# Will this change to a Trainium2 kernel pass its check?

The kernel runs 3 model parts in a row (internlm, longf, tinymoe) on the 8 cores of one Trainium2 chip. It is written with Tile and Bass and kept as a source tree under src/, which a build step joins into one file. The check builds it, runs it in the instruction-level simulator with the race detector on, and compares the outputs with a reference. The source before the change passes.

## The change

~~~diff
--- a/src/internlm/attend.py
+++ b/src/internlm/attend.py
@@ -1,5 +1,5 @@
 from src.common import softmax
-from src.internlm.config import GROUP, TILES
+from src.internlm.config import FIRST, GROUP, TILES
 def where(k, u):
     i, g = u // GROUP, u % GROUP
     if i < TILES - 1:
@@ -32,5 +32,9 @@
     softmax.mix_pe(k, u, k.bank[7][:, 0:128], [k.t.v[:, j] for j in range(i + 1)], [(k.s.ve, i + 1), (k.s.me, u)])
 def mixed_dve(k, u):
     i, g = u // GROUP, u % GROUP
-    softmax.mixed(k, u, k.bank[7][:, 0:128], k.t.mine[:, i, 128 * g : 128 * g + 128], k.nc.vector)
+    mix, mine = k.bank[7][:, 0:128], k.t.mine[:, i]
+    if i == 0:
+        softmax.mixed(k, u, mix.rearrange("e (q t) -> e q t", t=FIRST), mine.rearrange("e (q h t) -> e h q t", h=GROUP, t=FIRST)[:, g], k.nc.vector)
+    else:
+        softmax.mixed(k, u, mix, mine[:, 128 * g : 128 * g + 128], k.nc.vector)
 
--- a/src/internlm/config.py
+++ b/src/internlm/config.py
@@ -5,12 +5,11 @@
 SCALE = 0.088388348
 UNITS = TILES * GROUP
 FIRST = 32
-OWN = FIRST + 128
 RANGES = ((0, 384), (768, 640))
 BLOCKS = 8
-STEPS = ((0, 3, 0), (3, 6, 1), (6, 8, 1))
+STEPS = ((0, 3, 0), (3, 7, 1), (7, 8, 1))
 MIX0_IN, MIX1_IN = 8 * 2, 4 * 8 + 4 * 4
-MIX_OUT = 8 * 2 + 2 * 2 * 8 + 2 * 2 * 4
+MIX0_OUT, MIX1_OUT = 8 * 2, 2 * 2 * 8 + 2 * 2 * 4
 def block(ap, b):
     return ap[:, 0:384].rearrange("p (q b) -> p b q", b=3)[:, b] if b < 3 else ap[:, 128 * b : 128 * b + 128]
 def tile_of(rank):
--- a/src/internlm/deliver.py
+++ b/src/internlm/deliver.py
@@ -1,9 +1,10 @@
 from src.common.exchange import send
 from src.common.routes import CORES, EIGHT, IDS, rank, to_any
-from src.internlm.config import BLOCKS, FIRST, MIX_OUT, columns_of, tile_of
+from src.internlm.config import BLOCKS, FIRST, MIX1_OUT, columns_of, tile_of
+from src.internlm.gather import sent_first
 def pe(k):
     pe, t, s = k.nc.tensor, k.t, k.s
-    pe.wait_ge(s.ys, 4)
+    pe.wait_ge(s.ys, 3)
     pe.wait_ge(s.ge, 2)
     for src, bank, n in ((t.yT, 2, 128), (t.yT0, 3, FIRST)):
         for b in range(BLOCKS):
@@ -11,7 +12,8 @@
         last.then_inc(s.nt, 1)
 def act(k):
     a, t, s = k.nc.scalar, k.t, k.s
-    a.wait_ge(s.x1s, MIX_OUT)
+    a.wait_ge(s.x1s, MIX1_OUT)
+    sent_first(k, a)
     for n, (dst, bank, rows) in enumerate(((t.yn, 2, 128), (t.yn0, 3, FIRST))):
         a.wait_ge(s.nt, n + 1)
         src = k.bank16[bank][0:rows]
--- a/src/internlm/gather.py
+++ b/src/internlm/gather.py
@@ -1,21 +1,22 @@
 from src.common.exchange import send_all
 from src.common.routes import IDS, NEAR, order, rank
-from src.internlm.config import FIRST, GROUP, MIX_OUT, OWN, tile_of
+from src.internlm.config import FIRST, GROUP, MIX0_OUT, MIX1_OUT, tile_of
 def pool(k, i):
     g, t, s = k.nc.gpsimd, k.t, k.s
     for arm in g.switch_core_id(n=IDS):
         g.wait_ge(s.me, GROUP * (i + 1))
-        to, moves = t.mixT[:, rank(arm)], {}
-        for peer in order(rank(arm)):
-            if i == 0:
-                lo = FIRST * (tile_of(peer) - 1)
-                moves[peer] = [(to[:, h, 0:FIRST], t.mine[:, 0, 128 * h + lo : 128 * h + lo + FIRST], 0) for h in range(GROUP)]
-            elif i == tile_of(peer):
-                moves[peer] = [(to[:, h, FIRST:OWN], t.mine[:, i, 128 * h : 128 * h + 128], 0) for h in range(GROUP)]
-        if i:
-            send_all(g, arm, moves, s.x1r1, s.x1s)
-        else:
-            send_all(g, arm, moves, s.x1r0, s.x1s, NEAR, 16)
+        me = rank(arm)
+        to = t.mixT[:, me].rearrange("e h t -> e (h t)")
+        send_all(g, arm, {peer: [(to, t.mine[:, i], 0)] for peer in order(me) if i == tile_of(peer)}, s.x1r1, s.x1s)
+def first_pool(k):
+    g, t, s = k.nc.gpsimd, k.t, k.s
+    for arm in g.switch_core_id(n=IDS):
+        g.wait_ge(s.me, GROUP)
+        me = rank(arm)
+        to, mine = t.mixT0[:, me].rearrange("e h t -> e (h t)"), t.mine[:, 0].rearrange("e (q n) -> e q n", n=GROUP * FIRST)
+        send_all(g, arm, {peer: [(to, mine[:, tile_of(peer) - 1], 0)] for peer in order(me)}, s.x1r0, s.x1s0, NEAR, 8)
 def sent_pool(k):
-    k.nc.gpsimd.wait_ge(k.s.x1s, MIX_OUT)
+    k.nc.gpsimd.wait_ge(k.s.x1s, MIX1_OUT)
+def sent_first(k, engine):
+    engine.wait_ge(k.s.x1s0, MIX0_OUT)
 
--- a/src/internlm/output.py
+++ b/src/internlm/output.py
@@ -1,8 +1,10 @@
 from src.common.matmul import accumulate
-from src.internlm.config import CHUNKS, FIRST, MIX0_IN, MIX1_IN, OWN, STEPS, UNITS, block
+from src.internlm.config import BLOCKS, CHUNKS, FIRST, MIX0_IN, MIX1_IN, STEPS, UNITS, block
 def blocks(k, n):
     lo, hi, bank = STEPS[n]
-    return k.bank[bank][:, 0 : OWN * (hi - lo)].rearrange("p (b t) -> p b t", t=OWN)
+    return k.bank[bank][:, 0 : 128 * (hi - lo)].rearrange("p (b t) -> p b t", t=128)
+def first_blocks(k):
+    return k.bank[STEPS[2][2]][:, 128 : 128 + FIRST * BLOCKS].rearrange("p (b t) -> p b t", t=FIRST)
 def begin_pe(k, n):
     pe, t, s, y, (lo, hi, _) = k.nc.tensor, k.t, k.s, blocks(k, n), STEPS[n]
     if n == 0:
@@ -12,25 +14,30 @@
         k.stream.wait(pe, "wo_rest")
         pe.wait_ge(s.te, UNITS)
     else:
-        pe.wait_ge(s.ys, 3)
+        pe.wait_ge(s.ys, 2)
     for b in range(lo, hi):
-        pe.matmul(y[:, b - lo, 0:FIRST], block(t.xo0, b), t.ident[0:FIRST, 0:FIRST], start=b == lo, stop=False, skip_group_check=True)
-    for b in range(lo, hi):
-        pe.matmul(y[:, b - lo, FIRST:OWN], block(t.xo, b), t.ident, start=False, stop=False, skip_group_check=True)
+        pe.matmul(y[:, b - lo], block(t.xo, b), t.ident, start=b == lo, stop=False, skip_group_check=True)
     if n == 0:
-        pe.wait_ge(s.x1r0, MIX0_IN)
         pe.wait_ge(s.x1r1, MIX1_IN)
 def block_pe(k, n, b, first=0, end=CHUNKS):
     t, (lo, hi, _) = k.t, STEPS[n]
     pairs = ((block(t.wo[:, c], b), t.mixT[:, c // 2, c % 2]) for c in range(first, end))
     last = accumulate(k.nc.tensor, blocks(k, n)[:, b - lo], pairs, new=False, done=end == CHUNKS)
-    if b == hi - 1 and end == CHUNKS:
+    if n < 2 and b == hi - 1 and end == CHUNKS:
         last.then_inc(k.s.oo, 1)
+def first_pe(k):
+    pe, t, y = k.nc.tensor, k.t, first_blocks(k)
+    for b in range(BLOCKS):
+        pe.matmul(y[:, b], block(t.xo0, b), t.ident[0:FIRST, 0:FIRST], start=False, stop=False, skip_group_check=True)
+    pe.wait_ge(k.s.x1r0, MIX0_IN)
+    for b in range(BLOCKS):
+        last = accumulate(pe, y[:, b], ((block(t.wo[:, c], b), t.mixT0[:, c // 2, c % 2]) for c in range(CHUNKS)), new=False)
+    last.then_inc(k.s.oo, 1)
 def dve(k, n):
-    dve, t, y, (lo, hi, _) = k.nc.vector, k.t, blocks(k, n), STEPS[n]
+    dve, t, (lo, hi, _) = k.nc.vector, k.t, STEPS[n]
     dve.wait_ge(k.s.oo, n + 1)
-    own = dve.tensor_copy(t.yT[:, lo:hi], y[:, :, FIRST:OWN])
-    if n == 0:
-        own.then_inc(k.s.ys, 1)
-    dve.tensor_copy(t.yT0[:, lo:hi], y[:, :, 0:FIRST]).then_inc(k.s.ys, 1)
+    last = dve.tensor_copy(t.yT[:, lo:hi], blocks(k, n))
+    if n == 2:
+        last = dve.tensor_copy(t.yT0, first_blocks(k))
+    last.then_inc(k.s.ys, 1)
 
--- a/src/internlm/plan.py
+++ b/src/internlm/plan.py
@@ -11,11 +11,11 @@
     "yT": (R1 + 36992, (128, 8, 128), BF), "yT0": (R1 + 39040, (128, 8, 32), BF), "yn": (R1 + 39552, (128, 1024), BF), "yn0": (R1 + 30336, (32, 1024), BF),
     "junk": (R4, (128, 2048), BF),
     "x": (A, (128, 5, 2048), BF), "wq": (A + 20480, (128, 16, 256), BF), "wk": (A + 28672, (128, 16, 128), BF), "wv": (A + 32768, (128, 16, 128), BF),
-    "wo": (B, (128, 16, 1024), BF), "mixT": (B + 32768, (128, 8, 2, 160), BF),
+    "wo": (B, (128, 16, 1024), BF), "mixT": (B + 32768, (128, 8, 2, 128), BF), "mixT0": (B + 36864, (128, 8, 2, 32), BF),
 }
 LOCAL = "idl con sq tx xe acc rp ra ve kt ke sc mx ex rc nm pt te pv me oo ys nt nv".split()
 REMOTE = ["x1r0", "x1r1", "y0r"]
-SENT = ["x1s", "y0s"]
+SENT = ["x1s", "x1s0", "y0s"]
 def load(k):
     t, ins, load = k.t, k.ins, k.stream.load
     rows = lambda i: (t.x[:, i], ins["internlm_x"][128 * i : 128 * i + 128, :])
--- a/src/longf/attend.py
+++ b/src/longf/attend.py
@@ -11,7 +11,7 @@
     if u == FIRST_UNIT:
         free = [(k.s.ld, 2), (k.s.la, 2), (k.s.con, RANKED)]
     else:
-        free = {1: [], 2: [(k.s.ys, 2)]}.get(u - FIRST_UNIT, [(k.s.ex, u - 2)])
+        free = {1: [], 2: [(k.s.ys, 1)]}.get(u - FIRST_UNIT, [(k.s.ex, u - 2)])
     if u == FIRST_UNIT + HEADS:
         free = [*free, (k.s.x2h, HALO)]
     rows, b = slice(64 * (h % 2), 64 * (h % 2) + 64), h // 2
--- a/src/longf/handover.py
+++ b/src/longf/handover.py
@@ -23,6 +23,8 @@
         g.tensor_copy(t.lown, t.lx[:, l, :, :, lo : lo + 64]).then_inc(s.xl, 1)
 def out_sp(k):
     k.nc.sync.wait_ge(k.s.x2s, X_OUT)
+    k.nc.sync.wait_ge(k.s.x2r0, X_IN)
+    k.nc.sync.wait_ge(k.s.x2r1, X_IN)
 def halo_out_sp(k):
     k.nc.sync.wait_ge(k.s.x2hs, HALO)
 def sent_pool(k):
--- a/src/longf/mlp.py
+++ b/src/longf/mlp.py
@@ -50,7 +50,7 @@
     if q == 0:
         if tile == 0:
             pe.wait_ge(s.xf, 1)
-            pe.wait_ge(s.ys, 4)
+            pe.wait_ge(s.ys, 3)
             pe.wait_ge(s.gp, 3)
             k.stream.wait(pe, "bdown", "wd")
         for lo, hi in parts:
--- a/src/order/attention.py
+++ b/src/order/attention.py
@@ -11,6 +11,7 @@
     plan.load_rest(k)
     lplan.load_small(k)
     mplan.load_small(k)
+    mplan.load_pieces(k, 1, 2)
     k.here = k.nc.sync.partition_id() == 0
 def pe(k):
     warm.ones_pe(k, 8, 6)
@@ -141,7 +142,6 @@
         project.sums(k, 0, half, k.nc.gpsimd)
     for half in range(2):
         project.sums(k, 1, half, k.nc.gpsimd)
-    gather.pool(k, 0)
     for half in range(2):
         project.sums(k, 2, half, k.nc.gpsimd)
     gather.pool(k, 1)
--- a/src/order/longf.py
+++ b/src/order/longf.py
@@ -1,33 +1,34 @@
 from src.common import warm
+from src.internlm import gather
 from src.internlm import output as first
 from src.longf import attend, handover, plan, project, scatter
 from src.tinymoe import plan as mplan
 def sp(k):
     handover.out_sp(k)
-    mplan.load_pieces(k, 1, 3)
+    mplan.load_pieces(k, 2, 3)
     plan.load_output(k)
     mplan.load_pieces(k, 3, 4)
     plan.load_up(k)
 def pe(k):
     first.begin_pe(k, 1)
-    for b in (3, 4, 5):
+    for b in (3, 4, 5, 6):
         first.block_pe(k, 1, b)
-    warm.pe(k, 14, 6)
+    warm.pe(k, 10, 6)
     for n in range(2):
         project.pe(k, n)
     for u in (10, 11, 12):
         attend.scores_pe(k, u)
     first.begin_pe(k, 2)
     attend.turn_pe(k, 10)
-    first.block_pe(k, 2, 6, 0, 8)
+    first.block_pe(k, 2, 7, 0, 4)
     attend.turn_pe(k, 11)
     attend.mix_pe(k, 10)
-    first.block_pe(k, 2, 6, 8, 16)
+    first.block_pe(k, 2, 7, 4, 8)
     attend.turn_pe(k, 12)
     attend.mix_pe(k, 11)
-    first.block_pe(k, 2, 7, 0, 8)
+    first.block_pe(k, 2, 7, 8, 12)
     attend.mix_pe(k, 12)
-    first.block_pe(k, 2, 7, 8, 16)
+    first.block_pe(k, 2, 7, 12, 16)
     for u in (13, 14, 15):
         attend.scores_pe(k, u)
     attend.turn_pe(k, 13)
@@ -50,6 +51,7 @@
 def pool(k):
     handover.sent_pool(k)
     handover.halo_pool(k)
+    gather.first_pool(k)
     scatter.pool(k)
 PROGRAMS = (sp, pool, pe, act, dve)
 
--- a/src/order/mlp.py
+++ b/src/order/mlp.py
@@ -15,8 +15,8 @@
     enter.sent_sp(k)
 def pe(k):
     gates.pe(k)
+    first.first_pe(k)
     output.begin_pe(k)
-    warm.pe(k, 12, 6)
     output.pe(k)
     warm.pe(k, 3, 6)
     output.pair_pe(k)
~~~

## Review

The change splits the first-tile mix exchange into its own tile mixT0, moves it later, and moves the piece load earlier. Which files make up src/ and how are they named?

~~~text
$ wc -l src/*
    1 src/NAME
  206 src/build.py
   32 src/common/arena.py
   41 src/common/consts.py
   30 src/common/exchange.py
   28 src/common/layernorm.py
    5 src/common/matmul.py
    6 src/common/root.py
   26 src/common/routes.py
   51 src/common/softmax.py
   24 src/common/stream.py
    6 src/common/types.py
    9 src/common/warm.py
   35 src/internlm/attend.py
   20 src/internlm/config.py
   38 src/internlm/deliver.py
   20 src/internlm/gather.py
   22 src/internlm/heads.py
   13 src/internlm/norm.py
   35 src/internlm/output.py
   54 src/internlm/plan.py
   44 src/internlm/project.py
   23 src/internlm/turn.py
   37 src/longf/attend.py
   16 src/longf/config.py
   41 src/longf/finish.py
   29 src/longf/handover.py
   63 src/longf/mlp.py
   37 src/longf/output.py
   31 src/longf/parts.py
   41 src/longf/plan.py
   37 src/longf/project.py
   14 src/longf/scatter.py
   47 src/main.py
  156 src/order/attention.py
   37 src/order/experts.py
   54 src/order/longf.py
   72 src/order/mlp.py
   10 src/schedule.py
   12 src/tinymoe/config.py
   30 src/tinymoe/down.py
   64 src/tinymoe/enter.py
   39 src/tinymoe/experts.py
   22 src/tinymoe/gates.py
   44 src/tinymoe/plan.py
   48 src/tinymoe/reduce.py
 1750 total
~~~

The listing showed src/internlm/plan.py with 54 lines, which the change edits for mixT and mixT0. Which offsets and which load order does that plan set for the tiles of the first phase?

~~~text
$ cat -n src/internlm/plan.py | sed -n '1,54p'
1	from src.common.arena import A, B, R1, R4
2	from src.common.routes import IDS, rank
3	from src.common.types import BF, F32
4	from src.internlm.config import CHUNKS, FIRST, TILES, columns_of, tile_of
5	PLACES = {
6	    "gain": (R1, (128, 16), BF), "cs": (R1 + 32, (128, 2, 5, 64), BF), "ssq": (R1 + 1312, (128, 8), F32), "rms": (R1 + 1344, (128, 8), F32),
7	    "lnv": (R1 + 1376, (128, 8), F32), "stat": (R1 + 1408, (128, 16, 4), F32), "rot": (R1 + 1664, (128, 2, 4, 3, 64), F32),
8	    "qk": (R1 + 7808, (128, 2, 3, 128), BF), "qkT": (R1 + 9344, (128, 3, 640), BF), "v": (R1 + 13184, (128, 5, 128), BF), "hT": (R1 + 14464, (128, 2, 16, 128), BF),
9	    "p": (R1 + 22656, (128, 2, 640), BF), "pn": (R1 + 25216, (128, 2, 640), BF), "pT": (R1 + 27776, (128, 2, 640), BF),
10	    "mine": (R1 + 30336, (128, 5, 256), BF), "xo": (R1 + 32896, (128, 1024), BF), "xo0": (R1 + 34944, (32, 1024), BF),
11	    "yT": (R1 + 36992, (128, 8, 128), BF), "yT0": (R1 + 39040, (128, 8, 32), BF), "yn": (R1 + 39552, (128, 1024), BF), "yn0": (R1 + 30336, (32, 1024), BF),
12	    "junk": (R4, (128, 2048), BF),
13	    "x": (A, (128, 5, 2048), BF), "wq": (A + 20480, (128, 16, 256), BF), "wk": (A + 28672, (128, 16, 128), BF), "wv": (A + 32768, (128, 16, 128), BF),
14	    "wo": (B, (128, 16, 1024), BF), "mixT": (B + 32768, (128, 8, 2, 160), BF),
15	}
16	LOCAL = "idl con sq tx xe acc rp ra ve kt ke sc mx ex rc nm pt te pv me oo ys nt nv".split()
17	REMOTE = ["x1r0", "x1r1", "y0r"]
18	SENT = ["x1s", "y0s"]
19	def load(k):
20	    t, ins, load = k.t, k.ins, k.stream.load
21	    rows = lambda i: (t.x[:, i], ins["internlm_x"][128 * i : 128 * i + 128, :])
22	    by_chunk = lambda n: ins["internlm_" + n].rearrange("(p c) n -> p c n", c=CHUNKS)
23	    half = lambda dst, n, h: (dst[:, 8 * h : 8 * h + 8], by_chunk(n)[:, 8 * h : 8 * h + 8])
24	    by_tile = lambda n: ins["internlm_" + n].rearrange("(i p) e -> p i e", p=128)
25	    load("x0", rows(0))
26	    load("gain", (t.gain, ins["internlm_g_a"].rearrange("(p c) -> p c", c=CHUNKS)))
27	    numbers = {w: k.stream.book(w, 2) for w in ("wk", "wv")}
28	    for h in range(2):
29	        for w in ("wk", "wv"):
30	            k.stream.start(numbers[w][h], *half(getattr(t, w), "w_" + w[1], h))
31	        if h == 0:
32	            load("x1", rows(1))
33	    load("wq", half(t.wq, "w_q", 0), half(t.wq, "w_q", 1))
34	    load("x2", rows(2))
35	    load("turn", (t.cs[:, 0], by_tile("cos")), (t.cs[:, 1], by_tile("sin")))
36	    for i in range(3, TILES):
37	        load(f"x{i}", rows(i))
38	def load_output(k):
39	    t, x, w = k.t, k.ins["internlm_x"], k.ins["internlm_w_o"].rearrange("(c p) n -> p c n", p=128)
40	    numbers = k.stream.book("xo", 4), k.stream.book("wo_first", 4)
41	    for arm in k.nc.sync.switch_core_id(n=IDS):
42	        me = rank(arm)
43	        rows = [(t.xo, 128 * tile_of(me), 128), (t.xo0, FIRST * (tile_of(me) - 1), FIRST)]
44	        own = [(dst[:, to : to + n], x[r : r + m, lo : lo + n]) for dst, r, m in rows for lo, to, n in columns_of(me)]
45	        lo, to, n = columns_of(me)[0]
46	        first = [(t.wo[:, c : c + 4, to : to + n], w[:, c : c + 4, lo : lo + n]) for c in range(0, CHUNKS, 4)]
47	        for j, part in zip((*numbers[0], *numbers[1]), (*own, *first)):
48	            k.stream.start(j, *part)
49	def load_rest(k):
50	    w, numbers = k.ins["internlm_w_o"].rearrange("(c p) n -> p c n", p=128), k.stream.book("wo_rest", 8)
51	    for arm in k.nc.sync.switch_core_id(n=IDS):
52	        lo, to, n = columns_of(rank(arm))[1]
53	        for j, (c, a) in zip(numbers, ((c, a) for c in range(0, CHUNKS, 4) for a in (0, n // 2))):
54	            k.stream.start(j, k.t.wo[:, c : c + 4, to + a : to + a + n // 2], w[:, c : c + 4, lo + a : lo + a + n // 2])
~~~

The plan showed yn0 over mine at R1+30336, and wo in region B, which first_pe of the change reads later than before. What does the second phase run on each engine in src/order/longf.py?

~~~text
$ cat -n src/order/longf.py | sed -n '1,54p'
1	from src.common import warm
2	from src.internlm import output as first
3	from src.longf import attend, handover, plan, project, scatter
4	from src.tinymoe import plan as mplan
5	def sp(k):
6	    handover.out_sp(k)
7	    mplan.load_pieces(k, 1, 3)
8	    plan.load_output(k)
9	    mplan.load_pieces(k, 3, 4)
10	    plan.load_up(k)
11	def pe(k):
12	    first.begin_pe(k, 1)
13	    for b in (3, 4, 5):
14	        first.block_pe(k, 1, b)
15	    warm.pe(k, 14, 6)
16	    for n in range(2):
17	        project.pe(k, n)
18	    for u in (10, 11, 12):
19	        attend.scores_pe(k, u)
20	    first.begin_pe(k, 2)
21	    attend.turn_pe(k, 10)
22	    first.block_pe(k, 2, 6, 0, 8)
23	    attend.turn_pe(k, 11)
24	    attend.mix_pe(k, 10)
25	    first.block_pe(k, 2, 6, 8, 16)
26	    attend.turn_pe(k, 12)
27	    attend.mix_pe(k, 11)
28	    first.block_pe(k, 2, 7, 0, 8)
29	    attend.mix_pe(k, 12)
30	    first.block_pe(k, 2, 7, 8, 16)
31	    for u in (13, 14, 15):
32	        attend.scores_pe(k, u)
33	    attend.turn_pe(k, 13)
34	    for u in (14, 15):
35	        attend.turn_pe(k, u)
36	        attend.mix_pe(k, u - 1)
37	    attend.mix_pe(k, 15)
38	def act(k):
39	    for n in range(2):
40	        project.act(k, n)
41	    for step, u in zip("xxtxttxxtxtt", (10, 11, 10, 12, 11, 12, 13, 14, 13, 15, 14, 15)):
42	        (attend.exp_act if step == "x" else attend.turned_act)(k, u)
43	def dve(k):
44	    first.dve(k, 1)
45	    for n in range(2):
46	        project.dve(k, n)
47	    steps = {"m": attend.max_dve, "w": attend.weigh_dve, "o": attend.mixed_dve}
48	    for step, u in zip("mmwmwowoommwmwowoo", (10, 11, 10, 12, 11, 10, 12, 11, 12, 13, 14, 13, 15, 14, 13, 15, 14, 15)):
49	        steps[step](k, u)
50	def pool(k):
51	    handover.sent_pool(k)
52	    handover.halo_pool(k)
53	    scatter.pool(k)
54	PROGRAMS = (sp, pool, pe, act, dve)
~~~

The change places first_pe in src/order/mlp.py between gates.pe and output.begin_pe, so that file gives its neighbours. What is the order of every engine in that phase?

~~~text
$ cat -n src/order/mlp.py | sed -n '1,72p'
1	from src.common import warm
2	from src.internlm import deliver
3	from src.internlm import output as first
4	from src.longf import finish, mlp, output, parts, plan, scatter
5	from src.tinymoe import enter, gates
6	from src.tinymoe import plan as mplan
7	def sp(k):
8	    scatter.out_sp(k)
9	    plan.load_down(k)
10	    mplan.load_pieces(k, 4, 5)
11	    mlp.out_sp(k)
12	    mplan.load_pieces(k, 5, 7)
13	    parts.out_sp(k)
14	    mplan.load_pieces(k, 7, 8)
15	    enter.sent_sp(k)
16	def pe(k):
17	    gates.pe(k)
18	    output.begin_pe(k)
19	    warm.pe(k, 12, 6)
20	    output.pe(k)
21	    warm.pe(k, 3, 6)
22	    output.pair_pe(k)
23	    warm.pe(k, 7, 6)
24	    mlp.turn_pe(k)
25	    warm.pe(k, 26, 6)
26	    for q in range(3):
27	        mlp.up_pe(k, q)
28	    for tile in range(2):
29	        for q in range(3):
30	            mlp.down_pe(k, tile, q)
31	    deliver.pe(k)
32	    warm.pe(k, 16, 5)
33	    finish.pe(k)
34	    for _ in enter.owners(k.nc.tensor):
35	        warm.pe(k, 8, 5)
36	        enter.pair_pe(k)
37	        warm.pe(k, 3, 5)
38	        enter.pick_pe(k)
39	        warm.pe(k, 26, 5)
40	def act(k):
41	    output.act(k)
42	    k.nc.scalar.preload_act_table_set("gelu_apprx_tanh_and_others")
43	    for q in range(3):
44	        mlp.gelu_act(k, q)
45	    k.nc.scalar.preload_act_table_set("natural_log_exp_and_others")
46	    parts.copy_act(k)
47	    deliver.act(k)
48	    finish.act(k)
49	    for _ in enter.owners(k.nc.scalar):
50	        enter.squares_act(k)
51	        enter.rms_act(k)
52	def dve(k):
53	    first.dve(k, 2)
54	    gates.diagonal_dve(k)
55	    gates.dve(k)
56	    output.dve(k)
57	    mlp.turned_dve(k)
58	    output.rest_dve(k)
59	    parts.copy_dve(k)
60	    parts.add_dve(k)
61	    finish.dve(k)
62	    for _ in enter.owners(k.nc.vector):
63	        enter.scale_dve(k)
64	        enter.picked_dve(k)
65	def pool(k):
66	    mlp.share_pool(k)
67	    parts.pool(k, 0)
68	    parts.pool(k, 1)
69	    deliver.pool(k, range(3, 8))
70	    enter.pool(k)
71	    deliver.pool(k, range(3))
72	PROGRAMS = (sp, pool, pe, act, dve)
~~~

The orders showed gates.pe ahead of first_pe on the tensor engine, and first.dve(k, 2) ahead of gates.diagonal_dve and gates.dve on the vector engine. Does gates.pe wait for the vector engine, and which bank does it write?

~~~text
$ cat -n src/tinymoe/gates.py | sed -n '1,22p'
1	from src.common.types import ALU
2	from src.longf.config import FIRST_UNIT, UNITS
3	from src.tinymoe.config import EXPERTS, TOKENS
4	def diagonal_dve(k):
5	    dve, t, gp = k.nc.vector, k.t, k.s.gp
6	    k.stream.wait(dve, "gates")
7	    dve.wait_ge(k.s.idl, 16)
8	    dve.wait_ge(k.s.xl, 1)
9	    dve.tensor_copy(t.gtf, t.gt).then_inc(gp, 1)
10	    dve.wait_ge(gp, 1)
11	    for e in range(EXPERTS):
12	        last = dve.tensor_scalar(t.diag[:, e], t.ident[0:TOKENS, 0:TOKENS], t.gtf[:, e : e + 1], None, ALU.mult)
13	    last.then_inc(gp, 1)
14	def pe(k):
15	    pe, t, s = k.nc.tensor, k.t, k.s
16	    pe.wait_ge(s.gp, 2)
17	    pe.wait_ge(s.me, FIRST_UNIT + UNITS)
18	    pe.matmul(k.bank[7][:, 0 : EXPERTS * TOKENS], t.ones[0:TOKENS, :], t.diag.rearrange("t e u -> t (e u)"), start=True, stop=True).then_inc(s.gq, 1)
19	def dve(k):
20	    dve, t, s = k.nc.vector, k.t, k.s
21	    dve.wait_ge(s.gq, 1)
22	    dve.tensor_copy(t.gb.rearrange("p e t -> p (e t)"), k.bank[7][:, 0 : EXPERTS * TOKENS]).then_inc(s.gp, 1)
~~~

src/order/longf.py showed longf units scored after first.begin_pe(k, 2), and in the change bank 1 stays open across these units until first_pe, in src/order/mlp.py. In which bank does each longf unit score, and with which waits?

~~~text
$ cat -n src/longf/attend.py | sed -n '1,37p'
1	from src.common import softmax
2	from src.common.consts import RANKED
3	from src.longf.config import FIRST_UNIT, HALO, HEADS
4	def where(u):
5	    t, h = divmod(u - FIRST_UNIT, HEADS)
6	    return t, h, 256 + 128 * t
7	def scores_bank(k, u):
8	    return k.bank[(5, 6, 0)[(u - FIRST_UNIT) % 3]]
9	def scores_pe(k, u):
10	    t, h, n = where(u)
11	    if u == FIRST_UNIT:
12	        free = [(k.s.ld, 2), (k.s.la, 2), (k.s.con, RANKED)]
13	    else:
14	        free = {1: [], 2: [(k.s.ys, 2)]}.get(u - FIRST_UNIT, [(k.s.ex, u - 2)])
15	    if u == FIRST_UNIT + HEADS:
16	        free = [*free, (k.s.x2h, HALO)]
17	    rows, b = slice(64 * (h % 2), 64 * (h % 2) + 64), h // 2
18	    masks = [(k.t.near, 128)] if t == 0 else [(k.t.far, 0), (k.t.near, 256)]
19	    softmax.scores_pe(k, u, scores_bank(k, u), [(k.t.q[rows, b, 128 * t : 128 * t + 128], k.t.kk[rows, b, 0:n], 0)], masks, free)
20	def max_dve(k, u):
21	    softmax.max_dve(k, u, scores_bank(k, u), where(u)[2])
22	def exp_act(k, u):
23	    softmax.exp_act(k, u, scores_bank(k, u), where(u)[2])
24	def weigh_dve(k, u):
25	    softmax.weigh_dve(k, u, where(u)[2])
26	def turn_pe(k, u):
27	    softmax.turn_pe(k, u, where(u)[2], k.bank16[4 - 2 * (u % 2)], [(k.s.te, u - 1)])
28	def turned_act(k, u):
29	    softmax.turned(k, u, where(u)[2], k.bank16[4 - 2 * (u % 2)], k.nc.scalar)
30	def mix_bank(k, u):
31	    return k.bank[7 - 4 * (u % 2)][0:64, 0:128]
32	def mix_pe(k, u):
33	    t, h, n = where(u)
34	    softmax.mix_pe(k, u, mix_bank(k, u), [k.t.vv[:, j, 64 * h : 64 * h + 64] for j in range(n // 128)], [(k.s.me, max(u - 1, FIRST_UNIT))])
35	def mixed_dve(k, u):
36	    t, h, n = where(u)
37	    softmax.mixed(k, u, mix_bank(k, u), k.t.lmix[:, h, 128 * t : 128 * t + 128], k.nc.vector)
~~~

src/tinymoe/gates.py showed that gates.pe waits at line 16 for gp 2, which diagonal_dve raises at lines 9 and 13, and first.dve(k, 2) stands ahead. Which lines of src/ name diagonal_dve, gp, oo or first.dve?

~~~text
$ grep -rnE 'diagonal_dve|\bgp\b|\boo\b|first\.dve|output\.dve|gates\.pe|\bgates\b' src
src/tinymoe/gates.py:4:def diagonal_dve(k):
src/tinymoe/gates.py:5:    dve, t, gp = k.nc.vector, k.t, k.s.gp
src/tinymoe/gates.py:6:    k.stream.wait(dve, "gates")
src/tinymoe/gates.py:9:    dve.tensor_copy(t.gtf, t.gt).then_inc(gp, 1)
src/tinymoe/gates.py:10:    dve.wait_ge(gp, 1)
src/tinymoe/gates.py:13:    last.then_inc(gp, 1)
src/tinymoe/gates.py:16:    pe.wait_ge(s.gp, 2)
src/tinymoe/gates.py:22:    dve.tensor_copy(t.gb.rearrange("p e t -> p (e t)"), k.bank[7][:, 0 : EXPERTS * TOKENS]).then_inc(s.gp, 1)
src/tinymoe/plan.py:14:LOCAL = "gp gq rq xs hp hw hr hs mg mu sl sb hd dw yy pd pa sm su".split()
src/tinymoe/plan.py:27:        return [(s.oo, 3)]
src/tinymoe/plan.py:32:    k.stream.load("gates", (k.t.gt, k.ins["tinymoe_gates"][:]))
src/internlm/output.py:28:        last.then_inc(k.s.oo, 1)
src/internlm/output.py:31:    dve.wait_ge(k.s.oo, n + 1)
src/internlm/plan.py:16:LOCAL = "idl con sq tx xe acc rp ra ve kt ke sc mx ex rc nm pt te pv me oo ys nt nv".split()
src/common/arena.py:20:    7: "mix of a unit; gates of the expert layer; longf down; rows of the expert layer (5 and 6 too)",
src/order/longf.py:44:    first.dve(k, 1)
src/order/mlp.py:5:from src.tinymoe import enter, gates
src/order/mlp.py:17:    gates.pe(k)
src/order/mlp.py:53:    first.dve(k, 2)
src/order/mlp.py:54:    gates.diagonal_dve(k)
src/order/mlp.py:55:    gates.dve(k)
src/order/mlp.py:56:    output.dve(k)
src/order/attention.py:137:    output.dve(k, 0)
src/longf/mlp.py:54:            pe.wait_ge(s.gp, 3)
~~~

The listing showed src/main.py with 47 lines. How does it run the programs of the phases on the engines?

~~~text
$ cat -n src/main.py | sed -n '1,47p'
1	from contextlib import nullcontext
2	from types import SimpleNamespace
3	from src import schedule
4	from src.common import arena, consts, stream
5	from src.common.types import BF
6	from src.internlm import plan as internlm
7	from src.longf import plan as longf
8	from src.tinymoe import plan as tinymoe
9	EIGHT = ("core_a", "core_b", "hbm")
10	FOUR = ("core_b", "hbm")
11	def input_shard_spec():
12	    return {
13	        **{f"internlm_{n}": (None, EIGHT) for n in ("w_q", "w_k", "w_v")},
14	        **{f"longf_{n}": (None, FOUR) for n in ("w_q", "w_k", "w_v", "w_up")}, "longf_w_down": (FOUR, None),
15	        **{f"longf_{n}": (FOUR,) for n in ("b_q", "b_k", "b_v", "b_up")},
16	        **{f"tinymoe_{n}": (EIGHT, None, None) for n in ("w_gate", "w_up", "w_down")}, "tinymoe_gates": (None, EIGHT),
17	    }
18	def section(k, name, programs, begun, outputs):
19	    k.t.used.clear()
20	    done = {}
21	    with k.tc.tile_critical(name=name, done=done):
22	        if begun:
23	            k.nc.sync.nop().then_inc(begun, 1)
24	        for program in programs:
25	            program(k)
26	        if begun:
27	            done[begun, 1] = [k.every, *(k.t.tensors[n] for n in sorted(k.t.used - set(outputs)))]
28	        done.update({(sem, 1): [k.t.tensors[n]] for n, sem in outputs.items()})
29	def tile_stack_internlm_longf_tinymoe_kernel(tc, ins, outs):
30	    nc = tc.nc
31	    k = SimpleNamespace(nc=nc, tc=tc, ins=ins, outs=outs)
32	    k.stream = stream.Stream(nc, tc)
33	    k.t = arena.place(nc, {**consts.PLACES, **internlm.PLACES, **longf.PLACES, **tinymoe.PLACES})
34	    k.bank, k.bank16, k.every = arena.banks(nc)
35	    k.t.tensors["y0"] = nc.dram_tensor("y0_rows", list(outs[0].shape), BF)[:]
36	    sems = {n: tc.alloc_semaphore(n, fresh=True) for n in internlm.REMOTE + longf.REMOTE + tinymoe.REMOTE}
37	    sems |= {n: tc.alloc_semaphore(n) for n in internlm.LOCAL + longf.LOCAL + tinymoe.LOCAL + internlm.SENT + longf.SENT + tinymoe.SENT}
38	    sems |= {n: tc.alloc_semaphore(n) for n in schedule.SEMAPHORES}
39	    k.s = SimpleNamespace(**sems)
40	    y1 = outs[1].rearrange("(r t) (h n) -> h t r n", t=64, h=2)
41	    stores = {"y0": [(outs[0][:], k.t.y0)], "y1": [(y1[h], k.t.y1[64 * h : 64 * h + 64]) for h in range(2)], "y2": [(outs[2][:], k.t.y2)]}
42	    last = None
43	    for name, programs, begun, outputs, stored in schedule.SECTIONS:
44	        section(k, name, programs, begun and getattr(k.s, begun), {n: getattr(k.s, sem) for n, sem in outputs.items()})
45	        for out, src in (pair for n in stored for pair in stores[n]):
46	            with tc.issue_after(last.ins) if last else nullcontext():
47	                last = nc.sync.dma_start(out, src, cond=k.here)
~~~

The change edits begin_pe, block_pe and dve of src/internlm/output.py, whose old version is the base. Which waits and increments of oo and ys does the base hold for steps 0 to 2?

~~~text
$ cat -n src/internlm/output.py | sed -n '1,35p'
1	from src.common.matmul import accumulate
2	from src.internlm.config import CHUNKS, FIRST, MIX0_IN, MIX1_IN, OWN, STEPS, UNITS, block
3	def blocks(k, n):
4	    lo, hi, bank = STEPS[n]
5	    return k.bank[bank][:, 0 : OWN * (hi - lo)].rearrange("p (b t) -> p b t", t=OWN)
6	def begin_pe(k, n):
7	    pe, t, s, y, (lo, hi, _) = k.nc.tensor, k.t, k.s, blocks(k, n), STEPS[n]
8	    if n == 0:
9	        k.stream.wait(pe, "xo", "wo_first")
10	        pe.wait_ge(s.ex, UNITS - 1)
11	    elif n == 1:
12	        k.stream.wait(pe, "wo_rest")
13	        pe.wait_ge(s.te, UNITS)
14	    else:
15	        pe.wait_ge(s.ys, 3)
16	    for b in range(lo, hi):
17	        pe.matmul(y[:, b - lo, 0:FIRST], block(t.xo0, b), t.ident[0:FIRST, 0:FIRST], start=b == lo, stop=False, skip_group_check=True)
18	    for b in range(lo, hi):
19	        pe.matmul(y[:, b - lo, FIRST:OWN], block(t.xo, b), t.ident, start=False, stop=False, skip_group_check=True)
20	    if n == 0:
21	        pe.wait_ge(s.x1r0, MIX0_IN)
22	        pe.wait_ge(s.x1r1, MIX1_IN)
23	def block_pe(k, n, b, first=0, end=CHUNKS):
24	    t, (lo, hi, _) = k.t, STEPS[n]
25	    pairs = ((block(t.wo[:, c], b), t.mixT[:, c // 2, c % 2]) for c in range(first, end))
26	    last = accumulate(k.nc.tensor, blocks(k, n)[:, b - lo], pairs, new=False, done=end == CHUNKS)
27	    if b == hi - 1 and end == CHUNKS:
28	        last.then_inc(k.s.oo, 1)
29	def dve(k, n):
30	    dve, t, y, (lo, hi, _) = k.nc.vector, k.t, blocks(k, n), STEPS[n]
31	    dve.wait_ge(k.s.oo, n + 1)
32	    own = dve.tensor_copy(t.yT[:, lo:hi], y[:, :, FIRST:OWN])
33	    if n == 0:
34	        own.then_inc(k.s.ys, 1)
35	    dve.tensor_copy(t.yT0[:, lo:hi], y[:, :, 0:FIRST]).then_inc(k.s.ys, 1)
~~~

The lists showed oo raised at one line, src/internlm/output.py line 28, and gp raised in src/tinymoe/gates.py; each section runs its programs inside tile_critical. What do docs say about whether tile_critical keeps each engine's program order?

~~~text
$ grep -rnE 'tile_critical|program order|in order' docs
(library or docs, not printed)
~~~

Bank 1 stays open from begin_pe(2) to first_pe, so later writers of bank 1 count. Which banks and which waits does src/longf/mlp.py hold for up and down, near the changed wait at line 53?

~~~text
$ cat -n src/longf/mlp.py | sed -n '1,63p'
1	from src.common.exchange import send_all
2	from src.common.matmul import accumulate
3	from src.common.routes import IDS, order, rank
4	from src.common.types import ACT
5	from src.longf.config import CHUNKS, FIRST_UNIT, HALF, HIDDEN, MATES, UNITS, X1_IN, X1_OUT
6	ROWS = (2, 3, 5)
7	def turn_pe(k):
8	    pe, s = k.nc.tensor, k.s
9	    pe.wait_ge(s.te, FIRST_UNIT + UNITS)
10	    pe.wait_ge(s.xb, 1)
11	    for c in range(3):
12	        last = pe.transpose(k.bank16[4][:, 128 * c : 128 * c + 128], k.t.x1b[:, 128 * c : 128 * c + 128], k.t.ident)
13	    last.then_inc(s.xt, 1)
14	def turned_dve(k):
15	    k.nc.vector.wait_ge(k.s.xt, 1)
16	    k.nc.vector.tensor_copy(k.t.x1T.rearrange("p c h t -> p (c h t)"), k.bank16[4][:, 0:HALF]).then_inc(k.s.xv, 1)
17	def share_pool(k):
18	    g, t, s = k.nc.gpsimd, k.t, k.s
19	    for arm in g.switch_core_id(n=IDS):
20	        g.wait_ge(s.xv, 1)
21	        me = rank(arm)
22	        own = (t.xg[:, me % MATES].rearrange("p c h t -> p (c h t)"), t.x1T.rearrange("p c h t -> p (c h t)"), 0)
23	        send_all(g, arm, {peer: [own] for peer in order(me)[::2]}, s.x4r, s.x4s)
24	def out_sp(k):
25	    k.nc.sync.wait_ge(k.s.x4s, X1_OUT)
26	def up_pe(k, q):
27	    pe, t, s, acc = k.nc.tensor, k.t, k.s, k.bank[ROWS[q]]
28	    if q == 0:
29	        k.stream.wait(pe, "bup", "wu")
30	        pe.wait_ge(s.me, FIRST_UNIT + UNITS)
31	    for f in range(2):
32	        lo = 128 * (2 * q + f)
33	        ones = t.ones[0:1, :].unsqueeze(1).to_broadcast([1, 2, 128])
34	        pe.matmul(acc[:, 256 * f : 256 * f + 256], t.rows[0:1, lo : lo + 128], ones, start=f == 0, stop=False, skip_group_check=True)
35	    if q == 0:
36	        pe.wait_ge(s.x4r, X1_IN)
37	    for f in range(2):
38	        lo = 128 * (2 * q + f)
39	        pairs = ((t.wu[:, c, lo : lo + 128], t.xg[:, :, c % 3, c // 3]) for c in range(CHUNKS))
40	        last = accumulate(pe, acc[:, 256 * f : 256 * f + 256], pairs, new=False)
41	    last.then_inc(s.up, 1)
42	def gelu_act(k, q):
43	    k.nc.scalar.wait_ge(k.s.up, q + 1)
44	    k.nc.scalar.activation(k.t.hid[:, 2 * q : 2 * q + 2].rearrange("p f t -> p (f t)"), k.bank[ROWS[q]], ACT.Gelu_apprx_tanh).then_inc(k.s.ge, 1)
45	def output_of(k, tile):
46	    return k.every[:, 6 * tile : 6 * tile + 2].rearrange("p b n -> p (b n)")[:, 0:768]
47	def down_pe(k, tile, q):
48	    pe, t, s, y = k.nc.tensor, k.t, k.s, output_of(k, tile)
49	    parts = ((0, 512), (512, 768))
50	    if q == 0:
51	        if tile == 0:
52	            pe.wait_ge(s.xf, 1)
53	            pe.wait_ge(s.ys, 4)
54	            pe.wait_ge(s.gp, 3)
55	            k.stream.wait(pe, "bdown", "wd")
56	        for lo, hi in parts:
57	            pe.matmul(y[:, lo:hi], t.quarter[32:33, :], t.rows[32:33, lo:hi], start=True, stop=False, skip_group_check=True)
58	    pe.wait_ge(s.ge, q + 1)
59	    for f in (2 * q, 2 * q + 1):
60	        for lo, hi in parts:
61	            last = pe.matmul(y[:, lo:hi], t.hid[:, f, 128 * tile : 128 * tile + 128], t.wd[:, f, lo:hi], start=False, stop=f == HIDDEN - 1, skip_group_check=True)
62	    if q == 2:
63	        last.then_inc(s.dn, 1)
~~~

The grep in docs pointed to docs/trainium-docs/programming-models/02-tile.md, where line 118 says the section body is raw Bass. Does the text around it say that each engine keeps its program order there?

~~~text
$ cat -n docs/trainium-docs/programming-models/02-tile.md | sed -n '112,165p'
(library or docs, not printed)
~~~

The docs describe the section body as raw Bass, with no waits put by Tile between the body's own instructions (with done=, waits for earlier work are still added); lines 112 to 165 do not state outright that traced order holds. The open question is whether the wait cycle on gp and oo stops the changed kernel.

## Verdict

1. The change takes the third increment of oo from block_pe (src/internlm/output.py line 28, now n < 2) and gives it to first_pe, placed after gates.pe in src/order/mlp.py.
2. Before, block_pe(k, 2, 7, 8, 16) raised oo to 3 in src/order/longf.py line 30, ahead of gates.pe.
3. Now the tensor engine stops first in gates.pe (src/tinymoe/gates.py line 16) until gp is 2. Lines 9 and 13, in diagonal_dve, supply those two increments; line 22 needs gq, which gates.pe itself raises.
4. The vector engine runs first.dve(k, 2) before diagonal_dve (src/order/mlp.py lines 53 and 54, unchanged). It waits for oo 3 (output.py line 31). The changed block_pe gives oo 2, for steps 0 and 1; the third comes from first_pe, behind gates.pe. Each engine waits for the other: a cycle. The section is raw Bass, so its engines likely keep this order.
5. Bank 1 between begin_pe(2) and first_pe: longf scores use banks 5, 6 and 0 (src/longf/attend.py line 8), and down waits for ys. yn0 over mine waits through sent_first.
6. Open: the banks of warm.pe. They weigh less than the cycle.

Forecast: deadlock.

## The check

~~~text
tile_stack_internlm_longf_tinymoe.py: 44 modules, 1606 lines
E   concourse.bass_interp.DeadlockException: Deadlock detected!
Core 4 deadlocked waiting for Sem161 (st), sem=0 is_ge 4 in I-16736
Core 4 deadlocked waiting for Sem176 (gp), sem=0 is_ge 2 in I-13045
Core 4 deadlocked waiting for Sem151 (oo), sem=2 is_ge 3 in I-17179
Core 4 deadlocked waiting for Sem168 (xv), sem=0 is_ge 1 in I-10769:  PL RemoteDMAHostgenTriggerAnt wait:S[xv]>=1 out=[dt.bfloat16@timed_kernel/xg_147_set+49152:[[1536, 4], [1, 384]], dt.bfloat16@timed_kernel/xg_147_set+61440:[[1536, 4], [1, 384]], dt.bfloat16@timed_kernel/xg_147_set+73728:[[1536, 4], [1, 384]], dt.bfloat16@timed_kernel/xg_147_set+86016:[[1536, 4], [1, 384]], dt.bfloat16@timed_kernel/xg_147_set:[[1536, 4], [1, 384]], dt.bfloat16@timed_kernel/xg_147_set+12288
Core 4 deadlocked waiting for Sem151 (oo), sem=2 is_ge 3 in I-10537
(cores stuck: [0, 1, 2, 3, 4, 5, 6, 7]; every core's waits and its program are in check.log)
1 failed
~~~

## Finding the cause

The run stopped with PE-side gp at 0 of 2 and oo at 2 of 3 on core 4. Which waits does check.log list for core 0, so that an independent second wait would show beside these?

~~~text
$ grep -rnE 'Core 0 deadlocked waiting.{0,70}' check.log
15843: Core 0 deadlocked waiting for Sem161 (st), sem=0 is_ge 4 in instruction I-16736
15844: Core 0 deadlocked waiting for Sem176 (gp), sem=0 is_ge 2 in instruction I-13045
15845: Core 0 deadlocked waiting for Sem151 (oo), sem=2 is_ge 3 in instruction I-17179
15846: Core 0 deadlocked waiting for Sem168 (xv), sem=0 is_ge 1 in instruction I-10775
15847: Core 0 deadlocked waiting for Sem151 (oo), sem=2 is_ge 3 in instruction I-10537
~~~

diag lies over lx at R2+3712, and diagonal_dve would run before the wait for oo 3. Which engine in src/longf/project.py reads lx, and does it do so before unit 15 of longf attention?

~~~text
$ cat -n src/longf/project.py | sed -n '1,37p'
1	from src.common.matmul import accumulate
2	from src.common.types import ACT, ALU
3	from src.longf.config import B_K, B_Q, B_V, CHUNKS, SCALE, X_IN
4	ORDER = (1, 0)
5	KBANK, QBANK = (2, 5), (3, 6)
6	def pe(k, n):
7	    pe, t, s, l = k.nc.tensor, k.t, k.s, ORDER[n]
8	    if n == 0:
9	        k.stream.wait(pe, "heads", "biases")
10	        pe.wait_ge(s.ex, 10)
11	    ones, row = t.ones[64:65, :], lambda at, lo, hi: t.rows[64:65, at + lo : at + hi]
12	    kacc, qacc = k.bank[KBANK[n]], k.bank[QBANK[n]]
13	    biases = [(kacc[:, 0:128], row(B_K, 0, 128), ones), (kacc[0:64, 128:256], row(B_Q, 128, 192), ones), (kacc[64:128, 128:256], row(B_K, 128, 192), ones),
14	              (qacc[:, 0:128], row(B_Q, 0, 128), ones), (qacc[:, 128:320], ones, row(B_V, 0, 192))]
15	    for j, (out, left, right) in enumerate(biases):
16	        pe.matmul(out, left, right, start=j in (0, 3), stop=False, skip_group_check=True)
17	    pe.wait_ge(getattr(s, f"x2r{l}"), X_IN)
18	    x = [t.lx[:, l, c // 3, c % 3] for c in range(CHUNKS)]
19	    accumulate(pe, kacc[:, 0:128], ((t.wk2[:, c, 0:128], x[c]) for c in range(CHUNKS)), new=False)
20	    for c in range(CHUNKS):
21	        pe.matmul(kacc[0:64, 128:256], t.wq2[:, c, 128:192], x[c], start=False, stop=c == CHUNKS - 1, skip_group_check=True)
22	        last = pe.matmul(kacc[64:128, 128:256], t.wk2[:, c, 128:192], x[c], start=False, stop=c == CHUNKS - 1, skip_group_check=True)
23	    last.then_inc(s.lk, 1)
24	    accumulate(pe, qacc[:, 0:128], ((t.wq2[:, c, 0:128], x[c]) for c in range(CHUNKS)), new=False)
25	    accumulate(pe, qacc[:, 128:320], ((x[c], t.wv2[:, c]) for c in range(CHUNKS)), new=False).then_inc(s.lq, 1)
26	def dve(k, n):
27	    dve, t, l, acc = k.nc.vector, k.t, ORDER[n], k.bank[KBANK[n]]
28	    here = slice(128 * l, 128 * l + 128)
29	    dve.wait_ge(k.s.lk, n + 1)
30	    dve.tensor_copy(t.kk[:, 0, here], acc[:, 0:128])
31	    dve.tensor_copy(t.kk[0:64, 1, here], acc[64:128, 128:256])
32	    dve.tensor_scalar(t.q[0:64, 1, here], acc[0:64, 128:256], SCALE, None, ALU.mult).then_inc(k.s.ld, 1)
33	def act(k, n):
34	    a, t, l, acc = k.nc.scalar, k.t, ORDER[n], k.bank[QBANK[n]]
35	    a.wait_ge(k.s.lq, n + 1)
36	    a.activation(t.q[:, 0, 128 * l : 128 * l + 128], acc[:, 0:128], ACT.Copy, scale=SCALE)
37	    a.copy(t.vv[:, l], acc[:, 128:320]).then_inc(k.s.la, 1)
~~~

The diag tile shares bytes with lx and later with part. Which lines of src/ use lx, diag, gtf or gb, so that an earlier diagonal_dve meets no unordered access?

~~~text
$ grep -rnE 't\.(lx|diag|gtf|gb|gt)\b' src
src/tinymoe/gates.py:9:    dve.tensor_copy(t.gtf, t.gt).then_inc(gp, 1)
src/tinymoe/gates.py:12:        last = dve.tensor_scalar(t.diag[:, e], t.ident[0:TOKENS, 0:TOKENS], t.gtf[:, e : e + 1], None, ALU.mult)
src/tinymoe/gates.py:18:    pe.matmul(k.bank[7][:, 0 : EXPERTS * TOKENS], t.ones[0:TOKENS, :], t.diag.rearrange("t e u -> t (e u)"), start=True, stop=True).then_inc(s.gq, 1)
src/tinymoe/gates.py:22:    dve.tensor_copy(t.gb.rearrange("p e t -> p (e t)"), k.bank[7][:, 0 : EXPERTS * TOKENS]).then_inc(s.gp, 1)
src/tinymoe/experts.py:32:    gate = t.gb[:, e].unsqueeze(1).to_broadcast([128, BLOCKS, TOKENS])
src/tinymoe/plan.py:32:    k.stream.load("gates", (k.t.gt, k.ins["tinymoe_gates"][:]))
src/longf/handover.py:11:        send_all(g, arm, {peer: [(t.lx[:, l, me % 2], t.yT[:, 0:3], 0)] for peer in order(me)[::2]}, getattr(s, f"x2r{l}"), s.x2s, NEAR)
src/longf/handover.py:23:        g.tensor_copy(t.lown, t.lx[:, l, :, :, lo : lo + 64]).then_inc(s.xl, 1)
src/longf/project.py:18:    x = [t.lx[:, l, c // 3, c % 3] for c in range(CHUNKS)]
~~~

The log lists five waits for core 0, on st, gp, oo, xv and oo, and the cycle on gp and oo is among them. project.pe reads lx on the tensor engine, and the accesses of lx, diag, gtf and gb are listed. Does the kernel run through when the gates steps stand ahead of first.dve(k, 2)?

The message names gp at 0 of 2 and oo at 2 of 3. In src/order/mlp.py the tensor engine runs gates.pe, which waits for gp 2 (src/tinymoe/gates.py line 16), ahead of first_pe. The vector engine runs first.dve(k, 2), which waits for oo 3, ahead of diagonal_dve, which supplies the two gp increments. The change moved the third oo increment into first_pe, behind gates.pe, so each engine waits for the other. With the gates steps first on the vector engine the cycle is gone. Their write of diag over lx stays ordered after project.pe: longf's last mixed_dve waits for pv of unit 15, which the tensor engine raises after these matmuls, and diagonal_dve waits for xl.

~~~diff
--- a/src/order/mlp.py
+++ b/src/order/mlp.py
@@ -50,9 +50,9 @@
         enter.squares_act(k)
         enter.rms_act(k)
 def dve(k):
-    first.dve(k, 2)
     gates.diagonal_dve(k)
     gates.dve(k)
+    first.dve(k, 2)
     output.dve(k)
     mlp.turned_dve(k)
     output.rest_dve(k)
~~~

The kernel likely passes: gates.pe gets gp 2 without oo, first_pe then raises oo to 3 and first.dve(k, 2) follows. The remaining risk is a second fault of the change that the deadlock hid, likely a race on memory whose order had come from the wait for oo.

~~~text
tile_stack_internlm_longf_tinymoe.py: 44 modules, 1606 lines
Relative error of output 0 in the simulator: 3.439e-03
Relative error of output 1 in the simulator: 5.694e-03
Relative error of output 2 in the simulator: 6.913e-03
1 passed
~~~

The fix was run again with one part left out at a time (lines of the changed kernel):
- src/order/mlp.py:53: needed; without it: E   concourse.bass_interp.DeadlockException: Deadlock detected!
- src/order/mlp.py:56: needed; without it: E   concourse.bass_interp.DeadlockException: Deadlock detected!

## Why

The change deadlocked on gp and oo. In src/order/mlp.py the tensor engine has gates.pe, which waits for gp 2, ahead of first_pe, into which the change had moved the third increment of oo. The vector engine had first.dve(k, 2), which waits for oo 3, ahead of diagonal_dve, which makes the first two increments of gp. The run stopped with gp at 0 of 2 and oo at 2 of 3. With first.dve(k, 2) moved behind gates.dve the kernel passed; with the old call left in as well, it deadlocked. The kernel failed where each engine waited ahead of the increment the other needed; it held with the third oo increment ahead of the gp wait (before the change) or the first two gp increments ahead of the oo 3 wait (in the fix).

Read before the verdict: src/internlm/plan.py:1-54, src/order/longf.py:1-54, src/order/mlp.py:1-72, src/tinymoe/gates.py:1-22, src/longf/attend.py:1-37, src/main.py:1-47, src/internlm/output.py:1-35, src/longf/mlp.py:1-63, docs/trainium-docs/programming-models/02-tile.md:112-165.
